# Will this change to a Trainium2 kernel pass its check?

The kernel runs 3 model parts in a row (pe, gru, lumina) on the 8 cores of one Trainium2 chip. It is written with Tile and Bass and kept as a source tree under src/, which a build step joins into one file. The check builds it, runs it in the instruction-level simulator with the race detector on, and compares the outputs with a reference. The source before the change passes.

## The change

~~~diff
--- a/src/common/softmax.py
+++ b/src/common/softmax.py
@@ -1,10 +1,12 @@
 from src.common.names import ACT, AXIS, P
 class Pass:
     def __init__(self, banks):
-        self.banks, self.count, self.written, self.read = banks, 0, {}, {}
+        self.banks, self.count, self.written, self.read, self.before = banks, 0, {}, {}, None
     def take(self, k):
         u = self.count
         self.count += 1
+        if u == 0 and self.before:
+            k.pe.after(*self.before)
         if u >= len(self.banks):
             k.pe.after(*self.read[u - len(self.banks)])
         return u, self.banks[u % len(self.banks)]
--- a/src/pe/attention.py
+++ b/src/pe/attention.py
@@ -63,18 +63,23 @@
     if h == 1:
         k.pool.after(k.dve, s.divided[job])
         k.x.scatter(f"mix{j}", sb.pe_mixall[:, :, own : own + each], sb.pe_mix[:, :, own : own + each])
-def begin(k, p):
+def begin(k, p, n):
     s = State()
     s.maxes = [call for job in JOBS for call in max_units(k, s, job)]
-    p.turns[1, 0].hold(k.pe)
+    for t in (0, 1):
+        p.turns[t, 1].hold(k.pe)
+    p.turns[0, 0].hold(k.pe)
     k.pe.after(k.pool, p.blank)
-    for which in range(2):
-        k.pe.after(k.act, p.raw[2, which])
+    k.pe.after(k.act, n.copied[TILES - 1])
+    early, s.max_ring = s.max_ring, softmax.Pass(BANKS_MAX[:1])
     for _ in range(4):
         s.maxes.pop(0)()
+    early.before, s.max_ring = s.max_ring.read[3], early
     return s
 def run(k, p, s):
     p.turns[2, 1].hold(k.pe)
+    for which in range(2):
+        k.pe.after(k.act, p.raw[2, which])
     tables.use(k, tables.ATTENTION)
     maxes = s.maxes
     units = [unit for job in JOBS for unit in units_of(job)]
--- a/src/pe/first.py
+++ b/src/pe/first.py
@@ -1,56 +1,105 @@
 from src.common import banks, rope, tables
 from src.pe import attention, norm, project
 from src.pe.config import CHUNKS, TILES, by_block
-PRODUCTS = {5: 0, 9: 1, 11: 2}
-ANGLES = {6: 0, 8: 1, 10: 2}
-ROTATE = {9: 0, 11: 1, 13: 2}
-IDLE = {2: 10, 3: 3, 4: 3, 5: 3, 10: 2}
+IDLE = {0: 10, 1: 3, 2: 3, 3: 3}
 def blank(k):
     nc, sb = k.nc, k.sb
     k.pool.chain(nc.gpsimd.memset(sb.pe_va[:, :, 64:192], 1.0))
     k.pool.chain(nc.gpsimd.memset(sb.pe_qa[64:128, :, :], 0.0))
     return k.pool.chain(nc.gpsimd.memset(sb.pe_ka[64:128, :, :], 1.0))
+class First:
+    def __init__(self, k, loads):
+        self.k, self.loads, self.n, self.p = k, loads, norm.Norm(), project.Chunks()
+        self.angles, self.marks, self.tables = rope.Tables(k.sb.pe_angx, project.BANK_SPARE), {}, {}
+    def stats(self, *tiles):
+        for t in tiles:
+            norm.stats(self.k, self.n, t, self.loads.x[t])
+            norm.rows(self.k, self.n, t)
+    def scale(self, t):
+        norm.scale(self.k, self.n, t)
+    def turn(self, t):
+        norm.turn(self.k, self.n, t, banks.of("tile"), project.BANK_SPARE, IDLE.get(t, 0))
+    def fold(self):
+        self.scaled, self.bias = project.fold(self.k, self.loads.qkv, self.loads.early)
+    def ready(self, i):
+        self.k.pe.after(self.k.act, self.n.copied[min(4 * i + 3, TILES - 1)])
+        self.k.pe.after(self.k.dve, self.scaled)
+    def product(self, i, which):
+        project.product(self.k, self.p, i, CHUNKS[i], which)
+    def value_product(self, i):
+        self.marks[i] = project.value_product(self.k, self.p, i, CHUNKS[i])
+    def values(self, i):
+        project.values(self.k, self.p, i, CHUNKS[i], self.marks[i], self.bias)
+    def spread(self, i):
+        sb, c = self.k.sb, CHUNKS[i]
+        self.loads.angles.done(self.k.pool)
+        self.make = self.angles.spread(self.k, [(sb.pe_angn[:, a, c[0] : c[0] + c[1]], by_block(out, c)) for a, out in enumerate((sb.pe_cosT, sb.pe_sinT))])
+    def table(self, i):
+        self.tables[i] = self.make()
+    def rotate(self, i, which, bank=None):
+        project.turn(self.k, self.p, i, CHUNKS[i], self.tables[i], which, bank)
 def run(k, loads):
-    sb = k.sb
-    n, p, marks = norm.Norm(), project.Chunks(), {}
-    angles = rope.Tables(sb.pe_angx, project.BANK_SPARE)
+    f = First(k, loads)
+    f.p.blank = blank(k)
     tables.use(k, tables.GATES)
     loads.consts.done(k.pe)
-    for t in range(TILES + 4):
-        if t < TILES:
-            norm.stats(k, n, t, loads.x[t])
-            norm.rows(k, n, t)
-        if 0 <= t - 1 < TILES:
-            norm.scale(k, n, t - 1)
-        if 0 <= t - 2 < TILES:
-            k.pe.after(k.act, angles.copied)
-            norm.turn(k, n, t - 2, banks.of("tile"), project.BANK_SPARE, IDLE.get(t, 0))
-        if t == 4:
-            scaled, bias = project.fold(k, loads.qkv, loads.early)
-        i = ANGLES.get(t)
-        if i is not None:
-            loads.angles.done(k.pool)
-            c = CHUNKS[i]
-            angles.add(k, [(sb.pe_angn[:, a, c[0] : c[0] + c[1]], by_block(out, c)) for a, out in enumerate((sb.pe_cosT, sb.pe_sinT))])
-        i = ROTATE.get(t)
-        if i is not None:
-            project.turn(k, p, i, CHUNKS[i], angles.copied, 1)
-            if i < 2:
-                project.turn(k, p, i, CHUNKS[i], angles.copied, 0)
-                project.values(k, p, i, CHUNKS[i], marks[i][2], bias)
-        i = PRODUCTS.get(t)
-        if i is not None:
-            marks[i] = project.products(k, p, i, CHUNKS[i], [(k.act, n.copied[t - 2]), (k.dve, scaled)])
-            project.raw(k, p, i, CHUNKS[i][3], marks[i])
-        if t == 8:
-            p.blank = blank(k)
-        if t == 12:
-            s = attention.begin(k, p)
-    k.norms, p.last, p.angles = n, marks[2][2], angles.copied
+    f.stats(0, 1)
+    for t in range(3):
+        f.scale(t)
+        f.turn(t)
+        f.stats(t + 2)
+    f.scale(3)
+    f.fold()
+    f.turn(3)
+    f.stats(5)
+    f.scale(4)
+    f.ready(0)
+    f.product(0, 1)
+    f.turn(4)
+    f.product(0, 0)
+    f.stats(6)
+    f.scale(5)
+    f.turn(5)
+    f.value_product(0)
+    f.stats(7)
+    f.scale(6)
+    f.turn(6)
+    f.spread(0)
+    f.stats(8)
+    f.scale(7)
+    f.turn(7)
+    f.table(0)
+    f.stats(9)
+    f.spread(1)
+    f.scale(8)
+    f.ready(1)
+    f.product(1, 1)
+    f.turn(8)
+    f.scale(9)
+    f.product(1, 0)
+    f.rotate(0, 1)
+    f.turn(9)
+    f.rotate(0, 0)
+    f.value_product(1)
+    f.values(0)
+    f.table(1)
+    f.spread(2)
+    f.rotate(1, 1)
+    f.ready(2)
+    f.product(2, 1)
+    s = attention.begin(k, f.p, f.n)
+    f.product(2, 0)
+    f.table(2)
+    f.rotate(1, 0)
+    f.values(1)
+    f.value_product(2)
+    f.rotate(2, 1)
+    p = f.p
+    k.norms, p.last, p.angles = f.n, f.marks[2], f.tables[2]
     def rest():
         k.pe.after(k.act, k.act.n)
-        project.turn(k, p, 2, CHUNKS[2], angles.copied, 0, project.BANK_SPARE)
-        project.values(k, p, 2, CHUNKS[2], marks[2][2], bias)
+        f.rotate(2, 0, project.BANK_SPARE)
+        f.values(2)
     p.rest = rest
     return p, s
 
--- a/src/pe/plan.py
+++ b/src/pe/plan.py
@@ -11,7 +11,7 @@
     ("pe_x", X_TILES, (P, 10, 1024), BF, "start", "qkv"),
     ("pe_hT", A0, (P, 8, 1280), BF, "start", "qkv"),
     ("pe_hn", W_DN + 32768, (P, 4, 1024), BF, "start", "qkv"),
-    ("pe_qb", A0 + 24576, (P, 2, 512), BF, "start", "qkv"),
+    ("pe_qb", A0 + 20736, (P, 2, 2, 512), BF, "start", "qkv"),
     ("pe_t1", A0 + 26624, (P, 2, 512), BF, "start", "qkv"),
     ("pe_t2", W_DN + 40960, (P, 2, 512), BF, "start", "qkv"),
     ("pe_cvb", A0 + 28672, (P, P), F32, "start", "qkv"),
--- a/src/pe/project.py
+++ b/src/pe/project.py
@@ -29,41 +29,34 @@
 class Chunks:
     def __init__(self):
         self.raw, self.turns, self.values = {}, {}, {}
-def products(k, s, i, chunk, ready):
+def product(k, s, i, chunk, which):
     nc, sb = k.nc, k.sb
     _, _, t0, n, _, _ = chunk
-    for line, mark in ready:
-        k.pe.after(line, mark)
-    marks = {}
-    for which, bank in ((1, BANK_K), (0, BANK_Q)):
-        ps = sb.bank(bank)[:, 0:n]
-        k.pe.after(k.act, s.raw.get((i - 1, which)))
-        for c in range(KC):
-            inst = nc.tensor.matmul(ps, lhsT=sb.w_qkv[:, which, c], rhs=sb.pe_hT[:, c, t0 : t0 + n], start=(c == 0), stop=(c == KC - 1))
-        marks[which] = k.pe.mark(inst)
+    ps = sb.bank((BANK_Q, BANK_K)[which])[:, 0:n]
+    k.pe.after(k.act, s.raw.get((i - 1, which)))
+    for c in range(KC):
+        inst = nc.tensor.matmul(ps, lhsT=sb.w_qkv[:, which, c], rhs=sb.pe_hT[:, c, t0 : t0 + n], start=(c == 0), stop=(c == KC - 1))
+    k.act.after(k.pe, k.pe.mark(inst))
+    before = s.turns.get((i - 2, which))
+    k.act.after(k.dve, before.raw if before else None)
+    s.raw[i, which] = k.act.mark(nc.scalar.activation(out=sb.pe_qb[:, i % 2, which, 0:n], in_=ps, func=ACT.Identity, bias=sb.v_cqk[:, which : which + 1], scale=1.0))
+def value_product(k, s, i, chunk):
+    nc, sb = k.nc, k.sb
+    _, _, t0, n, _, _ = chunk
     ps = sb.bank(BANK_V)[:, 0:n]
     k.pe.after(k.dve, s.values.get(i - 1))
     for t in range(n // P):
         for c in range(KC):
             at = t0 + t * P
             inst = nc.tensor.matmul(ps[:, t * P : (t + 1) * P], lhsT=sb.pe_hT[:, c, at : at + P], rhs=sb.w_qkv[:, 2, c], start=(c == 0), stop=(c == KC - 1))
-    marks[2] = k.pe.mark(inst)
-    return marks
-def raw(k, s, i, n, marks):
-    for which, bank in ((1, BANK_K), (0, BANK_Q)):
-        k.act.after(k.pe, marks[which])
-        before = s.turns.get((i - 1, which))
-        k.act.after(k.dve, before.raw if before else None)
-        s.raw[i, which] = k.act.mark(
-            k.nc.scalar.activation(out=k.sb.pe_qb[:, which, 0:n], in_=k.sb.bank(bank)[:, 0:n], func=ACT.Identity, bias=k.sb.v_cqk[:, which : which + 1], scale=1.0)
-        )
+    return k.pe.mark(inst)
 def turn(k, s, i, chunk, tables, which, bank=None):
     sb = k.sb
     _, _, t0, n, _, _ = chunk
     cols, dst = slice(t0, t0 + n), (sb.pe_qa, sb.pe_ka)[which]
     k.dve.after(k.act, tables)
     before, t1, t2 = s.turns.get((i - 1, which)), sb.pe_t1[:, which, 0:n], sb.pe_t2[:, which, 0:n]
-    mark = rope.products(k, sb.pe_qb[:, which, 0:n], (k.act, s.raw[i, which]), sb.pe_cosT[:, cols], sb.pe_sinT[:, cols], t1, t2, before.turned if before else None)
+    mark = rope.products(k, sb.pe_qb[:, i % 2, which, 0:n], (k.act, s.raw[i, which]), sb.pe_cosT[:, cols], sb.pe_sinT[:, cols], t1, t2, before.turned if before else None)
     if before:
         before.hold(k.pe)
     outs = [(slice(0, 64), dst[0:64, 0, cols], k.act), (slice(64, 128), dst[0:64, 1, cols], k.act)]
~~~

## Review

The diff splits products in src/pe/project.py into product and value_product, moves pe_qb to A0 + 20736 with two halves, and reorders src/pe/first.py. This look starts from the hunk in project.py: which banks do BANK_Q, BANK_K, BANK_V and BANK_SPARE name, and which waits do turn, values and fold set on the PE, ACT and DVE lines?

~~~text
$ cat -n src/pe/project.py | sed -n '1,80p'
1	from src.common import banks, rope
2	from src.common.names import ACT, ALU, P
3	from src.pe.config import KC
4	BANK_Q, BANK_K, BANKS_TURN, BANK_V, BANK_SPARE = (banks.of(n) for n in ("q", "k", "pair", "v", "spare"))
5	def fold(k, weights, early):
6	    nc, sb = k.nc, k.sb
7	    weights.done(k.pe)
8	    early.done(k.pe)
9	    ps, pv = sb.bank(BANK_Q), sb.bank(BANK_K)[:, 0:P]
10	    for i in range(2):
11	        for c in range(KC):
12	            nc.tensor.matmul(ps[:, i : i + 1], lhsT=sb.w_qkv[:, i, c], rhs=sb.v_ba[:, c : c + 1], start=(c == 0), stop=False)
13	        inst = nc.tensor.matmul(ps[:, i : i + 1], lhsT=sb.v_bqkv[:, i], rhs=sb.k_ones[0:1, 0:1], start=False, stop=True)
14	    qk = k.pe.mark(inst)
15	    for c in range(KC):
16	        nc.tensor.matmul(pv, lhsT=sb.v_ba[:, c : c + 1].broadcast_to([P, P]), rhs=sb.w_qkv[:, 2, c], start=(c == 0), stop=False)
17	    v = k.pe.mark(nc.tensor.matmul(pv, lhsT=sb.k_ones[0:1, :], rhs=sb.v_bqkv[:, 2], start=False, stop=True))
18	    early.done(k.dve)
19	    gains = k.dve.mark(nc.vector.tensor_copy(sb.v_gaf[:, :], sb.v_ga[:, :]))
20	    k.dve.after(k.pe, qk)
21	    nc.vector.tensor_copy(sb.v_cqk[:, :], ps[:, 0:2])
22	    k.act.after(k.pe, v)
23	    bias = k.act.mark(nc.scalar.copy(sb.pe_cvb[:, :], pv))
24	    k.dve.after(k.pe, v)
25	    k.dve.after(k.dve, gains)
26	    for c in range(KC):
27	        inst = nc.vector.tensor_scalar_mul(sb.w_qkv[:, :, c], sb.w_qkv[:, :, c], sb.v_gaf[:, c : c + 1])
28	    return k.dve.mark(inst), bias
29	class Chunks:
30	    def __init__(self):
31	        self.raw, self.turns, self.values = {}, {}, {}
32	def products(k, s, i, chunk, ready):
33	    nc, sb = k.nc, k.sb
34	    _, _, t0, n, _, _ = chunk
35	    for line, mark in ready:
36	        k.pe.after(line, mark)
37	    marks = {}
38	    for which, bank in ((1, BANK_K), (0, BANK_Q)):
39	        ps = sb.bank(bank)[:, 0:n]
40	        k.pe.after(k.act, s.raw.get((i - 1, which)))
41	        for c in range(KC):
42	            inst = nc.tensor.matmul(ps, lhsT=sb.w_qkv[:, which, c], rhs=sb.pe_hT[:, c, t0 : t0 + n], start=(c == 0), stop=(c == KC - 1))
43	        marks[which] = k.pe.mark(inst)
44	    ps = sb.bank(BANK_V)[:, 0:n]
45	    k.pe.after(k.dve, s.values.get(i - 1))
46	    for t in range(n // P):
47	        for c in range(KC):
48	            at = t0 + t * P
49	            inst = nc.tensor.matmul(ps[:, t * P : (t + 1) * P], lhsT=sb.pe_hT[:, c, at : at + P], rhs=sb.w_qkv[:, 2, c], start=(c == 0), stop=(c == KC - 1))
50	    marks[2] = k.pe.mark(inst)
51	    return marks
52	def raw(k, s, i, n, marks):
53	    for which, bank in ((1, BANK_K), (0, BANK_Q)):
54	        k.act.after(k.pe, marks[which])
55	        before = s.turns.get((i - 1, which))
56	        k.act.after(k.dve, before.raw if before else None)
57	        s.raw[i, which] = k.act.mark(
58	            k.nc.scalar.activation(out=k.sb.pe_qb[:, which, 0:n], in_=k.sb.bank(bank)[:, 0:n], func=ACT.Identity, bias=k.sb.v_cqk[:, which : which + 1], scale=1.0)
59	        )
60	def turn(k, s, i, chunk, tables, which, bank=None):
61	    sb = k.sb
62	    _, _, t0, n, _, _ = chunk
63	    cols, dst = slice(t0, t0 + n), (sb.pe_qa, sb.pe_ka)[which]
64	    k.dve.after(k.act, tables)
65	    before, t1, t2 = s.turns.get((i - 1, which)), sb.pe_t1[:, which, 0:n], sb.pe_t2[:, which, 0:n]
66	    mark = rope.products(k, sb.pe_qb[:, which, 0:n], (k.act, s.raw[i, which]), sb.pe_cosT[:, cols], sb.pe_sinT[:, cols], t1, t2, before.turned if before else None)
67	    if before:
68	        before.hold(k.pe)
69	    outs = [(slice(0, 64), dst[0:64, 0, cols], k.act), (slice(64, 128), dst[0:64, 1, cols], k.act)]
70	    s.turns[i, which] = rope.add(k, mark, BANKS_TURN[which] if bank is None else bank, n, t1, t2, outs)
71	def values(k, s, i, chunk, mark, bias):
72	    nc, sb = k.nc, k.sb
73	    _, _, t0, n, _, _ = chunk
74	    ps = sb.bank(BANK_V)[:, 0:n].rearrange("p (t f) -> p t f", f=P)
75	    a, tiles = t0 // P, n // P
76	    k.dve.after(k.pe, mark)
77	    k.dve.after(k.act, bias)
78	    for h, at in ((0, 0), (1, 192)):
79	        add = sb.pe_cvb[:, 64 * h : 64 * h + 64].unsqueeze(1).broadcast_to([P, tiles, 64])
80	        inst = nc.vector.tensor_tensor(out=sb.pe_va[:, a : a + tiles, at : at + 64], in0=ps[:, :, 64 * h : 64 * h + 64], in1=add, op=ALU.add)
~~~

Project.py lines 9 and 22 to 26 show fold using BANK_Q and BANK_K, and lines 74 to 77 show values reading BANK_V with waits on PE mark and ACT bias. The bank numbers come from banks.of, imported on line 1. Which bank numbers do q, k, pair, v, spare and tile get, and do any coincide?

~~~text
$ cat -n src/common/banks.py | sed -n '1,40p'
1	from src.common.stages import STAGES
2	ROWS = (
3	    ("tile", (0, 1), "start", "qkv", ()),
4	    ("q", (2,), "start", "qkv", ()),
5	    ("k", (3,), "start", "qkv", ()),
6	    ("pair", (4, 5), "start", "qkv", ()),
7	    ("v", (6,), "start", "qkv", ()),
8	    ("spare", (7,), "start", "qkv", ()),
9	    ("max", (0, 1, 2, 3), "qkv", "att", ("tile", "q", "k")),
10	    ("score", (4, 5), "att", "att", ()),
11	    ("out", (6, 7), "att", "att", ()),
12	    ("own", (2, 3), "wo", "wo", ()),
13	    ("wo", (0, 1, 2, 3), "wo", "wo", ("own",)),
14	    ("norm", (4, 5), "wo", "wo", ()),
15	    ("mod", (7,), "wo", "up", ()),
16	    ("warm_wo", (6,), "wo", "wo", ()),
17	    ("up", (0, 1, 2, 3, 6, 7, 4, 5), "up", "up", ("mod",)),
18	    ("down", (0, 1, 2, 3), "down", "down", ()),
19	    ("rows0", (4, 7), "gru_out", "gru_out", ()),
20	    ("gate_rx", (0, 1), "gru", "gru", ()),
21	    ("gate_z", (2, 3), "gru", "gru", ()),
22	    ("gate_h", (4,), "gru", "gru", ()),
23	    ("state", (5, 6), "down", "gru", ()),
24	    ("warm_gru", (7,), "gru", "gru", ()),
25	    ("shift", (7, 3), "gru", "gru", ("gate_z", "warm_gru")),
26	    ("angles", (1,), "gru", "gru", ("gate_rx",)),
27	    ("late", (1, 3), "gru", "gru_out", ("gate_rx", "gate_z", "shift", "angles")),
28	    ("norm_x", (0, 2), "gru_out", "l_in", ()),
29	    ("rows1_late", (5,), "gru_out", "l_in", ()),
30	    ("warm_in", (3,), "l_in", "l_in", ()),
31	    ("pack", (0, 1, 2), "l_qkv", "l_qkv", ()),
32	    ("mean", (3, 4, 5), "l_qkv", "l_qkv", ()),
33	    ("l_v", (6, 7), "l_qkv", "l_qkv", ()),
34	    ("l_score", (0, 1, 2), "l_att", "l_att", ()),
35	    ("l_max", (3, 4, 5), "l_att", "l_att", ()),
36	    ("l_out", (3, 4, 5), "l_att", "l_att", ("l_max",)),
37	    ("l_row", (6, 7), "l_att", "l_att", ()),
38	    ("warm_att", (7,), "l_att", "l_att", ("l_row",)),
39	    ("early", (7,), "l_att", "l_att", ("l_row", "warm_att")),
40	    ("part", (0, 1, 2, 6), "l_wo", "l_wo", ()),
~~~

The diff calls begin(k, p, n) in src/pe/attention.py with a one-entry softmax.Pass over BANKS_MAX[:1] and three holds in place of one. This look starts from that hunk: what are BANKS_MAX, JOBS and max_units, what does maxes.pop issue, and what else touches s.max_ring afterwards?

~~~text
$ cat -n src/pe/attention.py | sed -n '1,80p'
1	from src.common import banks, softmax, tables
2	from src.common.names import AXIS, P
3	from src.pe.config import CHUNKS, SCALE, TILES
4	PIECES = ((0, 640), (640, 640))
5	BANKS_MAX, BANKS_SCORE, BANKS_OUT = banks.of("max")[::2], banks.of("score"), banks.of("out")
6	JOBS = [(j, h) for j in range(len(CHUNKS)) for h in range(2)]
7	LEAD = 1
8	LATER = (1, 3)
9	class State:
10	    def __init__(self):
11	        self.max_ring, self.score_ring = softmax.Pass(BANKS_MAX), softmax.Pass(BANKS_SCORE)
12	        self.rows, self.scored, self.weighed, self.inverse, self.divided = {}, {}, {}, {}, {}
13	def max_units(k, s, job):
14	    sb, nc = k.sb, k.nc
15	    j, h = job
16	    _, _, t0, n, _, _ = CHUNKS[j]
17	    tiles = n // P
18	    def unit(t, i):
19	        k0, width = PIECES[i]
20	        softmax.max_unit(k, s.max_ring, sb.pe_qa[:, h, t0 + t * P : t0 + (t + 1) * P], sb.pe_ka[:, h], k0, width, sb.pe_m2[:, h, t, i : i + 1])
21	    def finish():
22	        m = sb.pe_m1[:, h, 0:tiles]
23	        k.dve.after(*s.max_ring.read[s.max_ring.count - 1])
24	        mark = k.dve.mark(nc.vector.reduce_max(out=m, in_=sb.pe_m2[:, h, 0:tiles], axis=AXIS.X))
25	        s.rows[job] = softmax.max_rows(k, m, mark, tiles, s.max_ring, sb.pe_qa[64:65, h, t0 : t0 + n], k.dve)
26	    return [lambda t=t, i=i: unit(t, i) for i in range(2) for t in range(tiles)] + [finish]
27	def units_of(job):
28	    tiles = 512 // CHUNKS[job[0]][3]
29	    return [(job, t, tiles) for t in range(0, TILES, tiles)]
30	def score(k, s, job, t, tiles):
31	    sb, (j, h) = k.sb, job
32	    _, _, t0, n, _, _ = CHUNKS[j]
33	    probs = (sb.pe_PT0, sb.pe_PT1)[h]
34	    if t == 0:
35	        k.pe.after(k.dve, s.rows[job])
36	    free = (k.pe, s.weighed.get((j - 1, h, t + tiles - 1)))
37	    keys = [sb.pe_ka[:, h, u * P : (u + 1) * P] for u in range(t, t + tiles)]
38	    s.scored[job, t] = softmax.score_unit(k, s.score_ring, sb.pe_qa[:, h, t0 : t0 + n], keys, n, SCALE, probs[:, t : t + tiles, 0:n], free)
39	def value(k, s, job, t, tiles):
40	    sb, (j, h) = k.sb, job
41	    n = CHUNKS[j][3]
42	    probs = (sb.pe_PT0, sb.pe_PT1)[h]
43	    if t == 0:
44	        k.pe.after(k.dve, s.divided.get((j - 1, h)))
45	    for u in range(t, t + tiles):
46	        s.weighed[j, h, u] = softmax.value_unit(k, sb.bank(BANKS_OUT[h])[:, 0:n], sb.pe_va[:, u, h * P : h * P + P], probs[:, u, 0:n], s.scored[job, t], u == 0, u == TILES - 1)
47	def invert(k, s, job):
48	    sb, (j, h) = k.sb, job
49	    n = CHUNKS[j][3]
50	    mine, sums = softmax.halves(h == 1)
51	    k.act.after(k.pe, s.weighed[j, h, TILES - 1])
52	    k.act.after(k.dve, s.divided.get((j - 1, h)))
53	    k.act.chain(softmax.log(k, sb.pe_ln[mine, 0:n], sb.bank(BANKS_OUT[h])[sums, 0:n]))
54	    s.inverse[job] = k.act.mark(softmax.inverse(k, sb.pe_rl[mine, 0:n], sb.pe_ln[mine, 0:n]))
55	def divide(k, s, job):
56	    sb, (j, h) = k.sb, job
57	    _, _, _, n, each, own = CHUNKS[j]
58	    mine = softmax.halves(h == 1)[0]
59	    src = sb.bank(BANKS_OUT[h])[mine, 0:n].rearrange("p (c w) -> p c w", w=each)
60	    rec = sb.pe_rl[mine, 0:n].rearrange("p (c w) -> p c w", w=each)
61	    k.dve.after(k.act, s.inverse[job])
62	    s.divided[job] = k.dve.mark(k.nc.vector.tensor_mul(sb.pe_mix[mine, :, own : own + each], src, rec))
63	    if h == 1:
64	        k.pool.after(k.dve, s.divided[job])
65	        k.x.scatter(f"mix{j}", sb.pe_mixall[:, :, own : own + each], sb.pe_mix[:, :, own : own + each])
66	def begin(k, p):
67	    s = State()
68	    s.maxes = [call for job in JOBS for call in max_units(k, s, job)]
69	    p.turns[1, 0].hold(k.pe)
70	    k.pe.after(k.pool, p.blank)
71	    for which in range(2):
72	        k.pe.after(k.act, p.raw[2, which])
73	    for _ in range(4):
74	        s.maxes.pop(0)()
75	    return s
76	def run(k, p, s):
77	    p.turns[2, 1].hold(k.pe)
78	    tables.use(k, tables.ATTENTION)
79	    maxes = s.maxes
80	    units = [unit for job in JOBS for unit in units_of(job)]
~~~

Banks.py gives tile 0 and 1, q 2, k 3, pair 4 and 5, v 6, spare 7: distinct, except max 0 to 3. Attention.py lines 69 to 72 hold turns[1, 0], blank and raw[2]. Open hazards: BANK_V, since value_product(1) stands before values(0); banks 0 to 3; spare; pe_qb bytes; lost turn holds. Which mark do lines 80 onward of values store, and when?

~~~text
$ cat -n src/pe/project.py | sed -n '71,95p'
71	def values(k, s, i, chunk, mark, bias):
72	    nc, sb = k.nc, k.sb
73	    _, _, t0, n, _, _ = chunk
74	    ps = sb.bank(BANK_V)[:, 0:n].rearrange("p (t f) -> p t f", f=P)
75	    a, tiles = t0 // P, n // P
76	    k.dve.after(k.pe, mark)
77	    k.dve.after(k.act, bias)
78	    for h, at in ((0, 0), (1, 192)):
79	        add = sb.pe_cvb[:, 64 * h : 64 * h + 64].unsqueeze(1).broadcast_to([P, tiles, 64])
80	        inst = nc.vector.tensor_tensor(out=sb.pe_va[:, a : a + tiles, at : at + 64], in0=ps[:, :, 64 * h : 64 * h + 64], in1=add, op=ALU.add)
81	    s.values[i] = k.dve.mark(inst)
~~~

The first.py hunk calls Tables.spread and make, while src/common/rope.py is unchanged by the diff, and attention.begin uses hold, read and take. Which lines of src define spread, hold, after, mark and chain, and where is the order between engines kept?

~~~text
$ grep -rnE 'def (spread|add|products|hold|after|mark|chain|bank|of|take|max_unit|max_rows|turn|stats|rows|scale)\b|\.copied|p\.last|p\.angles|p\.rest|\.angles\b' src
src/pe/first.py:26:            k.pe.after(k.act, angles.copied)
src/pe/first.py:32:            loads.angles.done(k.pool)
src/pe/first.py:37:            project.turn(k, p, i, CHUNKS[i], angles.copied, 1)
src/pe/first.py:39:                project.turn(k, p, i, CHUNKS[i], angles.copied, 0)
src/pe/first.py:43:            marks[i] = project.products(k, p, i, CHUNKS[i], [(k.act, n.copied[t - 2]), (k.dve, scaled)])
src/pe/first.py:49:    k.norms, p.last, p.angles = n, marks[2][2], angles.copied
src/pe/first.py:52:        project.turn(k, p, 2, CHUNKS[2], angles.copied, 0, project.BANK_SPARE)
src/pe/first.py:54:    p.rest = rest
src/pe/norm.py:7:        self.stats, self.roots, self.rows, self.turned, self.copied = {}, {}, {}, {}, {}
src/pe/norm.py:8:def stats(k, s, t, x_batch):
src/pe/norm.py:16:def rows(k, s, t):
src/pe/norm.py:22:def scale(k, s, t):
src/pe/norm.py:30:def turn(k, s, t, banks, spare, idle):
src/pe/norm.py:35:    k.pe.after(k.act, s.copied.get(t - 2))
src/pe/norm.py:42:    s.copied[t] = k.act.mark(nc.scalar.copy(dst, ps.rearrange("p k (c b) -> p k c b", b=16)))
src/pe/layer.py:14:        self.angles, self.own = Batch(tc, "angles"), Batch(tc, "own")
src/pe/layer.py:22:    load.angles(k, loads.angles)
src/pe/layer.py:32:    k.pe.after(k.act, projected.angles)
src/pe/mlp.py:53:    def turn(self, chunks):
src/pe/project.py:32:def products(k, s, i, chunk, ready):
src/pe/project.py:60:def turn(k, s, i, chunk, tables, which, bank=None):
src/pe/attention.py:84:    p.rest()
src/gru/output.py:19:    def add(self, g, i):
src/gru/output.py:36:def rows(k, x, mark, bank, out, line):
src/gru/layer.py:46:    def rows(self):
src/gru/state.py:33:def turn(k, g, s, zh, new, between):
src/gru/steps.py:31:def products(k, g, s):
src/common/arena.py:31:    def bank(self, first, count=1):
src/common/banks.py:60:def of(name):
src/common/lines.py:7:    def mark(self, inst):
src/common/lines.py:11:    def chain(self, inst):
src/common/lines.py:15:    def after(self, line, value):
src/common/rope.py:4:        self.wide, self.bank, self.turned, self.copied = wide, bank, 0, 0
src/common/rope.py:5:    def add(self, k, jobs):
src/common/rope.py:7:    def spread(self, k, jobs):
src/common/rope.py:16:    def turn(self, k, jobs, spread):
src/common/rope.py:19:        k.pe.after(k.act, self.copied)
src/common/rope.py:29:            self.copied = k.act.mark(nc.scalar.copy(out, cols.rearrange("p (t c b) -> p t c b", c=8, b=16)))
src/common/rope.py:30:        return self.copied
src/common/rope.py:34:    def hold(self, line):
(52 lines in all)
~~~

Values stores its DVE mark only at project.py line 81, so value_product(1), emitted before values(0), gets no mark from it. The grep shows rope.py lines 7 and 34 define spread and hold. In rope.py, which engines read and write in spread, turn, products and add, and does anything there order PE after the DVE's reads of BANK_V?

~~~text
$ cat -n src/common/rope.py | sed -n '1,70p'
1	from src.common.names import P
2	class Tables:
3	    def __init__(self, wide, bank):
4	        self.wide, self.bank, self.turned, self.copied = wide, bank, 0, 0
5	    def add(self, k, jobs):
6	        self.spread(k, jobs)()
7	    def spread(self, k, jobs):
8	        nc, sb = k.nc, k.sb
9	        k.pool.after(k.pe, self.turned)
10	        for i, (angles, _) in enumerate(jobs):
11	            n = angles.shape[1]
12	            for h in range(2):
13	                src = angles.unsqueeze(3).broadcast_to([P, n, 32, 2])
14	                spread = k.pool.mark(nc.gpsimd.tensor_copy(self.wide[:, 4 * i : 4 * i + n, h], src))
15	        return lambda: self.turn(k, jobs, spread)
16	    def turn(self, k, jobs, spread):
17	        nc, sb = k.nc, k.sb
18	        k.pe.after(k.pool, spread)
19	        k.pe.after(k.act, self.copied)
20	        ps = sb.bank_bf(self.bank)
21	        for i, (angles, _) in enumerate(jobs):
22	            for t in range(angles.shape[1]):
23	                src = self.wide[:, 4 * i + t].rearrange("p h i two -> p (h i two)")
24	                inst = nc.tensor.transpose(ps[:, (4 * i + t) * P : (4 * i + t + 1) * P], src, sb.k_ident[:, :])
25	        self.turned = k.pe.mark(inst)
26	        k.act.after(k.pe, self.turned)
27	        for i, (angles, out) in enumerate(jobs):
28	            cols = ps[:, 4 * i * P : (4 * i + angles.shape[1]) * P]
29	            self.copied = k.act.mark(nc.scalar.copy(out, cols.rearrange("p (t c b) -> p t c b", c=8, b=16)))
30	        return self.copied
31	class Turn:
32	    def __init__(self, raw, turned, read):
33	        self.raw, self.turned, self.read = raw, turned, read
34	    def hold(self, line):
35	        for pair in self.read:
36	            line.after(*pair)
37	def products(k, raw, raw_mark, cos, sin, t1, t2, free):
38	    k.dve.after(*raw_mark)
39	    k.dve.after(k.pe, free)
40	    k.nc.vector.tensor_mul(t1, raw, cos)
41	    return k.dve.mark(k.nc.vector.tensor_mul(t2, raw, sin))
42	def add(k, mark, bank, n, t1, t2, outs):
43	    nc, sb = k.nc, k.sb
44	    ps = sb.bank(bank)[:, 0:n]
45	    k.pe.after(k.dve, mark)
46	    nc.tensor.matmul(ps, lhsT=sb.k_ident[:, :], rhs=t1, start=True, stop=False)
47	    turned = k.pe.mark(nc.tensor.matmul(ps, lhsT=sb.k_turn[:, :], rhs=t2, start=False, stop=True))
48	    read = []
49	    for rows, dst, line in outs:
50	        line.after(k.pe, turned)
51	        read.append((line, line.mark((nc.scalar.copy if line is k.act else nc.vector.tensor_copy)(dst, ps[rows]))))
52	    return Turn(mark, turned, read)
~~~

The grep points to src/common/lines.py lines 7 to 15 for mark, chain and after. The fate of BANK_V hangs on them: what does after do with a value of None, does any line order accesses by itself, and are the marks counted on one semaphore per engine?

~~~text
$ cat -n src/common/lines.py | sed -n '1,60p'
1	class Line:
2	    def __init__(self, tc, engine, name):
3	        self.e, self.name = engine, name
4	        self.sem = tc.alloc_semaphore(f"line_{name}")
5	        self.n = 0
6	        self.seen = {}
7	    def mark(self, inst):
8	        inst.then_inc(self.sem, 1)
9	        self.n += 1
10	        return self.n
11	    def chain(self, inst):
12	        value = self.mark(inst)
13	        self.after(self, value)
14	        return value
15	    def after(self, line, value):
16	        if value and self.seen.get(line.name, 0) < value:
17	            self.e.wait_ge(line.sem, value)
18	            self.seen[line.name] = value
19	class Batch:
20	    def __init__(self, tc, name):
21	        self.name, self.sem, self.n = name, tc.alloc_semaphore(f"batch_{name}"), 0
22	    def load(self, engine, out, in_):
23	        engine.dma_start(out=out, in_=in_).then_inc(self.sem, 16)
24	        self.n += 16
25	        return self
26	    def done(self, line):
27	        if line.seen.get(self.name, 0) < self.n:
28	            line.e.wait_ge(self.sem, self.n)
29	            line.seen[self.name] = self.n
~~~

The diff moves pe_qb to A0 + 20736 with shape (P, 2, 2, 512) in BF, and the grep shows norm.turn waiting on copied. Which tiles does src/pe/plan.py place near A0 + 20736 to A0 + 24832, and in which stages do they live?

~~~text
$ cat -n src/pe/plan.py | sed -n '1,60p'
1	from src.common.names import BF, F32, P
2	W_QKV, W_O, W_UP, W_DN, A0 = 4096, 10240, 26624, 92160, 157696
3	X_TILES = W_DN + 45056
4	DN_HEAD = 16
5	ROWS = (
6	    ("w_qkv", W_QKV, (P, 3, 8, P), BF, "start", "qkv"),
7	    ("w_o", W_O, (P, 8, 1024), BF, "start", "wo"),
8	    ("w_up", W_UP, (P, 8, 8, 512), BF, "start", "up"),
9	    ("w_dn", W_DN, (P, DN_HEAD, 1024), BF, "start", "down"),
10	    ("w_dn_tail", W_DN + DN_HEAD * 2048, (P, 32 - DN_HEAD, 1024), BF, "att", "down"),
11	    ("pe_x", X_TILES, (P, 10, 1024), BF, "start", "qkv"),
12	    ("pe_hT", A0, (P, 8, 1280), BF, "start", "qkv"),
13	    ("pe_hn", W_DN + 32768, (P, 4, 1024), BF, "start", "qkv"),
14	    ("pe_qb", A0 + 24576, (P, 2, 512), BF, "start", "qkv"),
15	    ("pe_t1", A0 + 26624, (P, 2, 512), BF, "start", "qkv"),
16	    ("pe_t2", W_DN + 40960, (P, 2, 512), BF, "start", "qkv"),
17	    ("pe_cvb", A0 + 28672, (P, P), F32, "start", "qkv"),
18	    ("pe_qa", A0 + 29184, (P, 2, 1280), BF, "start", "att"),
19	    ("pe_ka", A0 + 34304, (P, 2, 1280), BF, "start", "att"),
20	    ("pe_va", A0 + 39424, (P, 10, 256), BF, "start", "att"),
21	    ("pe_cosT", A0 + 44544, (P, 1280), BF, "start", "qkv"),
22	    ("pe_sinT", A0 + 47104, (P, 1280), BF, "start", "qkv"),
23	    ("pe_mixall", A0 + 49664, (P, 8, 160), BF, "start", "wo"),
24	    ("v_bqkv", A0 + 53504, (1, 3, P), BF, "start", "qkv"),
25	    ("pe_angn", A0 + 52224, (P, 2, 10, 32), BF, "start", "qkv"),
26	    ("pe_angx", W_DN + 43008, (P, 8, 2, 32, 2), BF, "start", "qkv"),
27	    ("pe_PT0", A0, (P, 10, 512), BF, "att", "att"),
28	    ("pe_PT1", A0 + 10240, (P, 10, 512), BF, "att", "att"),
29	    ("pe_m2", A0 + 20480, (P, 2, 4, 2), F32, "att", "att"),
30	    ("pe_m1", A0 + 20608, (P, 2, 4), BF, "att", "att"),
31	    ("pe_ln", A0 + 20672, (P, 512), F32, "att", "att"),
32	    ("pe_rl", A0 + 22720, (P, 512), F32, "att", "att"),
33	    ("pe_mix", A0 + 24768, (P, 8, 160), BF, "att", "wo"),
34	    ("pe_xo", A0 + 44544, (P, 2, 1024), BF, "att", "att"),
35	    ("pe_xT", A0 + 52224, (P, 8, 160), BF, "att", "wo"),
36	    ("pe_x2", A0, (P, 8, 160), F32, "wo", "down"),
37	    ("pe_x2b", A0 + 5120, (P, 8, 160), BF, "wo", "wo"),
38	    ("pe_c", A0 + 7680, (P, 8, 160), F32, "wo", "wo"),
39	    ("pe_sq", A0 + 12800, (P, 8, 160), BF, "wo", "wo"),
40	    ("pe_h2", A0 + 15360, (P, 8, 160), BF, "wo", "up"),
41	    ("pe_rstd", A0 + 17920, (P, 2, 160), F32, "wo", "wo"),
42	    ("pe_hid", A0 + 29184, (P, 32, 160), BF, "up", "down"),
43	    ("pe_y0", A0 + 19200, (P, 8, 160), BF, "down", "l_att"),
44	    ("pe_y0n", A0 + 21760, (P, 2, 1024), BF, "down", "l_qkv"),
45	)
~~~

The grep shows norm.py line 35 as the wait of turn on copied and line 42 as the ACT copy, while the changed first.py drops the wait on angles.copied before norm.turn. What do stats, rows, scale and turn wait for, and does turn write the spare bank when idle is 0?

~~~text
$ cat -n src/pe/norm.py | sed -n '1,50p'
1	from src.common import consts
2	from src.common.warm import warm
3	from src.common.names import ALU
4	from src.pe.config import CHUNKS, EPS, KC
5	class Norm:
6	    def __init__(self):
7	        self.stats, self.roots, self.rows, self.turned, self.copied = {}, {}, {}, {}, {}
8	def stats(k, s, t, x_batch):
9	    nc, sb, slot = k.nc, k.sb, t % 3
10	    x = sb.pe_x[:, t]
11	    x_batch.done(k.dve)
12	    nc.vector.bn_stats(sb.v_st[:, slot, 0], x[:, 0:512])
13	    m = k.dve.mark(nc.vector.bn_stats(sb.v_st[:, slot, 1], x[:, 512:1024]))
14	    k.dve.after(k.dve, m)
15	    s.stats[t] = k.dve.mark(nc.vector.bn_aggr(sb.v_mv[:, slot], sb.v_st[:, slot].rearrange("p a b -> p (a b)")))
16	def rows(k, s, t):
17	    nc, sb, slot = k.nc, k.sb, t % 3
18	    rs = sb.v_rs[:, slot : slot + 1]
19	    k.pool.after(k.dve, s.stats[t])
20	    k.pool.chain(nc.gpsimd.tensor_scalar_add(rs, sb.v_mv[:, slot, 1:2], EPS))
21	    s.roots[t] = k.pool.mark(consts.inverse_root(k, rs, 1))
22	def scale(k, s, t):
23	    nc, sb, slot = k.nc, k.sb, t % 3
24	    k.dve.after(k.pool, s.roots[t])
25	    k.dve.after(k.dve, s.stats[t])
26	    k.dve.after(k.pe, s.turned.get(t - 4))
27	    s.rows[t] = k.dve.mark(
28	        nc.vector.tensor_scalar(out=sb.pe_hn[:, t % 4], in0=sb.pe_x[:, t], scalar1=sb.v_mv[:, slot, 0:1], scalar2=sb.v_rs[:, slot : slot + 1], op0=ALU.subtract, op1=ALU.mult)
29	    )
30	def turn(k, s, t, banks, spare, idle):
31	    nc, sb, bank = k.nc, k.sb, banks[t % 2]
32	    ps = sb.bank_bf(bank).rearrange("p (k t) -> p k t", k=KC)
33	    warm(k, spare, idle)
34	    k.pe.after(k.dve, s.rows[t])
35	    k.pe.after(k.act, s.copied.get(t - 2))
36	    for c in range(KC):
37	        inst = nc.tensor.transpose(ps[:, c], sb.pe_hn[:, t % 4, c:1024:KC], sb.k_ident[:, :])
38	    s.turned[t] = k.pe.mark(inst)
39	    first, blocks, at, n, _, _ = CHUNKS[min(t // 4, 2)]
40	    dst = sb.pe_hT[:, :, at : at + n].rearrange("p k (c i b) -> p k i c b", c=8, i=blocks)[:, :, t - first]
41	    k.act.after(k.pe, s.turned[t])
42	    s.copied[t] = k.act.mark(nc.scalar.copy(dst, ps.rearrange("p k (c b) -> p k c b", b=16)))
~~~

Lines.py 15 to 18: after skips None, and only explicit wait_ge calls appear. Plan.py: pe_hT ends at A0 + 20480, being 8 x 1280 x 2 bytes; new pe_qb spans A0 + 20736 to 24832, clear of pe_t1. The grep put bank at arena.py line 31: does the arena hand out raw PSUM, or something that Tile orders itself?

~~~text
$ cat -n src/common/arena.py | sed -n '1,60p'
1	from src.common.names import BF, F32, P
2	from src.common.stages import STAGES
3	FIRST, END = 16512, 229344
4	BANK = 512
5	WIDTH = {BF: 2, F32: 4}
6	def row_bytes(shape, dtype):
7	    n = WIDTH[dtype]
8	    for d in shape[1:]:
9	        n *= d
10	    return n
11	def clash(a, b):
12	    (_, at_a, shape_a, type_a, from_a, to_a), (_, at_b, shape_b, type_b, from_b, to_b) = a, b
13	    bytes_meet = at_a < at_b + row_bytes(shape_b, type_b) and at_b < at_a + row_bytes(shape_a, type_a)
14	    stage = STAGES.index
15	    return bytes_meet and stage(from_a) <= stage(to_b) and stage(from_b) <= stage(to_a)
16	class Arena:
17	    def __init__(self, nc, rows):
18	        self.rows = list(rows)
19	        for i, a in enumerate(self.rows):
20	            assert a[1] % 32 == 0 and FIRST + a[1] + row_bytes(a[2], a[3]) <= END, a
21	            for b in self.rows[:i]:
22	                assert not clash(a, b), (a, b)
23	        self._whole = {}
24	        for name, at, shape, dtype, _, _ in self.rows:
25	            self._whole[name] = nc.alloc_sbuf_tensor_at(name, list(shape), dtype, offset=FIRST + at)
26	            setattr(self, name, self._whole[name])
27	        self._psum = nc.alloc_psum_tensor("psum_banks", [P, 8 * BANK], F32)
28	    def whole(self, names):
29	        shapes = {name: shape for name, _, shape, _, _, _ in self.rows}
30	        return [*(self._whole[n][tuple(slice(None) for _ in shapes[n])] for n in names), self._psum[:, :]]
31	    def bank(self, first, count=1):
32	        return self._psum[:, first * BANK : (first + count) * BANK]
33	    def bank_bf(self, first, count=1):
34	        return self.bank(first, count).bitcast(BF)
~~~

Norm.py lines 30 to 42: only warm uses the spare bank and tile banks wait on copied. What are CHUNKS and TILES in src/pe/config.py, named by the import lines of first.py and norm.py?

~~~text
$ grep -rnE . src/pe/config.py
1:from src.common.names import CORES, P
2:TOKENS, WIDTH, HIDDEN = 1280, 1024, 4096
3:KC = WIDTH // P
4:TILES = TOKENS // P
5:OWN = TOKENS // CORES
6:EPS = 1e-5
7:SCALE = 0.125
8:CHUNKS = ((0, 4, 0, 512, 64, 0), (4, 4, 512, 512, 64, 64), (8, 2, 1024, 256, 32, 128))
9:def by_block(ap, chunk):
10:    _, blocks, at, n, _, _ = chunk
11:    return ap[:, at : at + n].rearrange("p (c i b) -> p i c b", c=CORES, i=blocks)
~~~

Nothing printed so far shows whether the race detector watches PSUM and how it judges order between engines. The open question for BANK_V is the name of the failure. Which lines of lib/concourse speak of races on memory or on PSUM?

~~~text
$ grep -rnE '[Rr]ace.?(detect|cond)|detect_race|[Dd]ata race' lib/concourse
(library or docs, not printed)
~~~

Arena.py lines 27 to 34 show bank as a slice of one PSUM tensor; config.py line 8 gives chunks 0 and 1 n = 512. In lib/concourse/bass.py the parameter detect_race_conditions is True by default; how the detector treats PSUM was not shown. Open: pe_qb against tile rows outside src/pe/plan.py, and softmax.max_unit, unread. Does the run report the unordered access to BANK_V?

## Verdict

1. The change splits products and emits value_product(1) before values(0) in first.run.
2. Before, products(1) ran at t = 9 after project.turn and values of chunk 0 in the same step, so k.pe.after(k.dve, s.values.get(i - 1)) (project.py 45) found the mark of line 81.
3. Now s.values.get(0) is None; Line.after (lines.py 16) skips it. PE rewrites bank 6 (banks.py 7), 512 F32 columns (config.py 8), while DVE reads the same columns (project.py 74-80). The DVE waits on PE marks[0] and ACT bias. PE's latest earlier DVE wait, in rope.add line 45, is on the products of rotate(0, 0), issued before values(0). Neither side orders the other: fires.
4. pe_qb, A0 + 20736 to 24832, misses pe_hT (ends 20480) and pe_t1 (26624) in plan.py; pe_m2 ends at 20544. Rows outside plan.py: unread, open; an overlap in both bytes and stages would trip arena.py 22.
5. qb halves: chunk 2 waits on turns[0, which].raw, already set. Closed.
6. Early maxes use bank pair 0, 1, begin holds copied[9]; bank pair 2, 3 waits for raw[2] in run. Holds are on ACT (project.py 69), in order. max_unit is unread: likely sound, open.
7. Spare: table transposes wait on copied (rope.py 19); warm comes earlier on PE. Waits name marks already issued, so a deadlock is unlikely.
Step 3 weighs most: data race.

Forecast: data race.

## The check

~~~text
tile_stack_pe_gru_lumina.py: 47 modules, 2032 lines
E   concourse.bass_interp.WorkerRaceCondition: Worker process crashed during simulation: 1 (exit code 1), 2 (exit code 1), 3 (exit code 1), 4 (exit code 1), 5 (exit code 1), 6 (exit code 1), 7 (exit code 1), 8 (exit code 1)
E   Worker 1 raised bass_rust.PsumBankConflict: PSUM bank conflict (core 0): PE WRITE(psum_banks) and the earlier DVE READ(psum_banks) both use PSUM bank 6, partitions 0-31, and nothing orders them: the earlier instruction is DVE instruction #56 and engine PE is only synchronized with DVE instructions through #54. Two engines may not access one 2048-byte PSUM bank within the same 32-partition quadrant at the same time, reads included and whether or not their bytes overlap (here partitions 0-127 on DVE and 0-127 on PE): the bank is one single-ported RAM per partition and the hardware does not arbitrate. On trn2 the NEFF runs to completion and NRT reports TRAINIUM_NC_ERROR_TYPE_PSUM_COLLISION (NRT_EXEC_COMPLETED_WITH_ERR, code 1004), a colliding read can return corrupted data and a colliding Activation or DVE write is mostly dropped; measured for every pairing of a PE write, an Activation read or write and a DVE read or write in one block, clean across quadrants and across banks. Order the two with a semaphore wait, or put them on different banks. (neuron-cc's scheduler fences such pai
E   Prior Instruction I-753 : DVE TensorTensor out=[dt.bfloat16@timed_kernel/pe_va_131_set+192:[[2560, 128], [256, 4], [1, 64]]] in=[dt.float32@psum_banks_set+3136:[[4096, 128], [128, 4], [1, 64]], dt.float32@timed_kernel/pe_cvb_128_set+64:[[128, 128], [0, 4], [1, 64]]] op=AluOpType.add  update:S[line_dve]++1 layer=timed_kernel
E   Current Instruction I-719 :  PE Matmult out=[dt.float32@psum_banks_set+3072:[[4096, 128], [1, 128]]] in=[dt.bfloat16@timed_kernel/w_qkv_117_set+2048:[[3072, 128], [1, 128]], dt.bfloat16@timed_kernel/pe_hT_123_set+512:[[10240, 128], [1, 128]]] start_tensor_calc=True stop_tensor_calc=False tile_size=(128, 128) tile_position=(0, 0)  layer=timed_kernel
E   Prior READ AP: PhysicalAccessPattern(ap=[[4096, 128], [128, 4], [1, 64]], offset=3136, dtype=dt.float32, dynamic_ap_info=None, memref='psum_banks', memsetref='psum_banks_set', shape_register=None, bass_ap=None)
E   Current WRITE AP: PhysicalAccessPattern(ap=[[4096, 128], [1, 128]], offset=3072, dtype=dt.float32, dynamic_ap_info=None, memref='psum_banks', memsetref='psum_banks_set', shape_register=None, bass_ap=None)
E   Prior Instruction Traceback:
E     File "test_sim_stack_pe_gru_lumina.py", line 1161, in test_tile_stack_pe_gru_lumina
E       _rtest()
E     File "test_sim_stack_pe_gru_lumina.py", line 867, in test_tile_stack_pe_gru_lumina
E       _ret = tile_stack_pe_gru_lumina_kernel(tc, ins, outs)
E     File "src/main.py:36, in tile_stack_pe_gru_lumina_kernel
E       schedule__run(k)
E     File "src/schedule.py:15, in schedule__run
E       schedule__stages(k)
E     File "src/schedule.py:20, in schedule__stages
E       y, entry, angles = pe_layer__run(k)
E     File "src/pe/layer.py:31, in pe_layer__run
E       projected, s = pe_first__run(k, loads)
E     File "src/pe/first.py:84, in pe_first__run
E       f.values(0)
E     File "src/pe/first.py:32, in values
E       pe_project__values(self.k, self.p, i, pe_config__CHUNKS[i], self.marks[i], self.bias)
E     File "src/pe/project.py:73, in pe_project__values
E       inst = nc.vector.tensor_tensor(out=sb.pe_va[:, a : a + tiles, at : at + 64], in0=ps[:, :, 64 * h : 64 * h + 64], in1=add, op=common_names__ALU.add)
E   Current Instruction Traceback:
E     File "test_sim_stack_pe_gru_lumina.py", line 1161, in test_tile_stack_pe_gru_lumina
E       _rtest()
E     File "test_sim_stack_pe_gru_lumina.py", line 867, in test_tile_stack_pe_gru_lumina
E       _ret = tile_stack_pe_gru_lumina_kernel(tc, ins, outs)
E     File "src/main.py:36, in tile_stack_pe_gru_lumina_kernel
E       schedule__run(k)
E     File "src/schedule.py:15, in schedule__run
E       schedule__stages(k)
E     File "src/schedule.py:20, in schedule__stages
E       y, entry, angles = pe_layer__run(k)
E     File "src/pe/layer.py:31, in pe_layer__run
E       projected, s = pe_first__run(k, loads)
E     File "src/pe/first.py:83, in pe_first__run
E       f.value_product(1)
...
E       self.marks[i] = pe_project__value_product(self.k, self.p, i, pe_config__CHUNKS[i])
E     File "src/pe/project.py:51, in pe_project__value_product
E       inst = nc.tensor.matmul(ps[:, t * common_names__P : (t + 1) * common_names__P], lhsT=sb.pe_hT[:, c, at : at + common_names__P], rhs=sb.w_qkv[:, 2, c], start=(c == 0), stop=(c == pe_config__KC - 1))
E   (The other workers' errors are in this exception's `raised`, and on stderr.)
1 failed
~~~

## Finding the cause

The run reports it: PE I-719 at first.py line 83 writes PSUM bank 6 while DVE I-753 at first.py line 84 reads it, PE being synchronized with DVE only through #54. In the changed first.py, what stands around lines 83 and 84, and do values(1) and value_product(2) stand in the safe order?

~~~text
$ cat -n src/pe/first.py | sed -n '40,108p'
40	        project.turn(self.k, self.p, i, CHUNKS[i], self.tables[i], which, bank)
41	def run(k, loads):
42	    f = First(k, loads)
43	    f.p.blank = blank(k)
44	    tables.use(k, tables.GATES)
45	    loads.consts.done(k.pe)
46	    f.stats(0, 1)
47	    for t in range(3):
48	        f.scale(t)
49	        f.turn(t)
50	        f.stats(t + 2)
51	    f.scale(3)
52	    f.fold()
53	    f.turn(3)
54	    f.stats(5)
55	    f.scale(4)
56	    f.ready(0)
57	    f.product(0, 1)
58	    f.turn(4)
59	    f.product(0, 0)
60	    f.stats(6)
61	    f.scale(5)
62	    f.turn(5)
63	    f.value_product(0)
64	    f.stats(7)
65	    f.scale(6)
66	    f.turn(6)
67	    f.spread(0)
68	    f.stats(8)
69	    f.scale(7)
70	    f.turn(7)
71	    f.table(0)
72	    f.stats(9)
73	    f.spread(1)
74	    f.scale(8)
75	    f.ready(1)
76	    f.product(1, 1)
77	    f.turn(8)
78	    f.scale(9)
79	    f.product(1, 0)
80	    f.rotate(0, 1)
81	    f.turn(9)
82	    f.rotate(0, 0)
83	    f.value_product(1)
84	    f.values(0)
85	    f.table(1)
86	    f.spread(2)
87	    f.rotate(1, 1)
88	    f.ready(2)
89	    f.product(2, 1)
90	    s = attention.begin(k, f.p, f.n)
91	    f.product(2, 0)
92	    f.table(2)
93	    f.rotate(1, 0)
94	    f.values(1)
95	    f.value_product(2)
96	    f.rotate(2, 1)
97	    p = f.p
98	    k.norms, p.last, p.angles = f.n, f.marks[2], f.tables[2]
99	    def rest():
100	        k.pe.after(k.act, k.act.n)
101	        f.rotate(2, 0, project.BANK_SPARE)
102	        f.values(2)
103	    p.rest = rest
104	    return p, s
~~~

The crash says nothing of the softmax hazard that stayed open: max_unit with the one-entry ring. The diff's hunk is in src/common/softmax.py. Which engine reads the two banks in max_unit, what does read hold, and does max_rows take from the same ring?

~~~text
$ cat -n src/common/softmax.py | sed -n '1,55p'
1	from src.common.names import ACT, AXIS, P
2	class Pass:
3	    def __init__(self, banks):
4	        self.banks, self.count, self.written, self.read, self.before = banks, 0, {}, {}, None
5	    def take(self, k):
6	        u = self.count
7	        self.count += 1
8	        if u == 0 and self.before:
9	            k.pe.after(*self.before)
10	        if u >= len(self.banks):
11	            k.pe.after(*self.read[u - len(self.banks)])
12	        return u, self.banks[u % len(self.banks)]
13	def max_unit(k, ring, q, keys, k0, n, out):
14	    nc = k.nc
15	    u, bank = ring.take(k)
16	    ps = k.sb.bank(bank, 2)
17	    for at in range(0, n, 512):
18	        m = min(512, n - at)
19	        inst = nc.tensor.matmul(ps[:, at : at + m], lhsT=q, rhs=keys[:, k0 + at : k0 + at + m], start=True, stop=True)
20	    ring.written[u] = k.pe.mark(inst)
21	    k.dve.after(k.pe, ring.written[u])
22	    ring.read[u] = (k.dve, k.dve.mark(nc.vector.reduce_max(out=out, in_=ps[:, 0:n], axis=AXIS.X)))
23	def max_rows(k, m, mark, count, ring, q_row, copier):
24	    nc = k.nc
25	    u, bank = ring.take(k)
26	    ps = k.sb.bank(bank)[64:65, 0 : count * P]
27	    k.pe.after(k.dve, mark)
28	    for i in range(count):
29	        inst = nc.tensor.matmul(ps[:, i * P : (i + 1) * P], lhsT=m[:, i : i + 1], rhs=k.sb.k_minus[:, :], start=True, stop=True)
30	    ring.written[u] = k.pe.mark(inst)
31	    copier.after(k.pe, ring.written[u])
32	    copy = nc.scalar.copy if copier is k.act else nc.vector.tensor_copy
33	    ring.read[u] = (copier, copier.mark(copy(q_row, ps)))
34	    return ring.read[u][1]
35	def score_unit(k, ring, q, keys, n, scale, probs, probs_free):
36	    nc = k.nc
37	    u, bank = ring.take(k)
38	    ps = k.sb.bank(bank)[:, 0 : len(keys) * n].rearrange("p (t n) -> p t n", n=n)
39	    for t, tile in enumerate(keys):
40	        inst = nc.tensor.matmul(ps[:, t], lhsT=tile, rhs=q, start=True, stop=True)
41	    ring.written[u] = k.pe.mark(inst)
42	    k.act.after(k.pe, ring.written[u])
43	    k.act.after(*probs_free)
44	    ring.read[u] = (k.act, k.act.mark(nc.scalar.activation(out=probs, in_=ps, func=ACT.Exp, scale=scale)))
45	    return ring.read[u][1]
46	def value_unit(k, out, values, probs, probs_mark, first, last):
47	    k.pe.after(k.act, probs_mark)
48	    return k.pe.mark(k.nc.tensor.matmul(out, lhsT=values, rhs=probs, start=first, stop=last))
49	def halves(odd):
50	    return (slice(64, 128), slice(0, 64)) if odd else (slice(0, 64), slice(64, 128))
51	def log(k, out, sums):
52	    return k.nc.scalar.activation(out=out, in_=sums, func=ACT.Ln)
53	def inverse(k, out, logs):
54	    return k.nc.scalar.activation(out=out, in_=logs, func=ACT.Exp, scale=-1.0)
~~~

The diff moves the waits for raw[2] into attention.run, and earlier output printed that function only to line 80, with p.rest() at line 84. In what order do run's remaining lines issue rest, the remaining maxima, scores and values, and which waits guard banks 2 to 7 there?

~~~text
$ cat -n src/pe/attention.py | sed -n '66,125p'
66	def begin(k, p, n):
67	    s = State()
68	    s.maxes = [call for job in JOBS for call in max_units(k, s, job)]
69	    for t in (0, 1):
70	        p.turns[t, 1].hold(k.pe)
71	    p.turns[0, 0].hold(k.pe)
72	    k.pe.after(k.pool, p.blank)
73	    k.pe.after(k.act, n.copied[TILES - 1])
74	    early, s.max_ring = s.max_ring, softmax.Pass(BANKS_MAX[:1])
75	    for _ in range(4):
76	        s.maxes.pop(0)()
77	    early.before, s.max_ring = s.max_ring.read[3], early
78	    return s
79	def run(k, p, s):
80	    p.turns[2, 1].hold(k.pe)
81	    for which in range(2):
82	        k.pe.after(k.act, p.raw[2, which])
83	    tables.use(k, tables.ATTENTION)
84	    maxes = s.maxes
85	    units = [unit for job in JOBS for unit in units_of(job)]
86	    later = {}
87	    for _ in range(9 - 4):
88	        maxes.pop(0)()
89	    p.rest()
90	    for _ in range(LEAD):
91	        maxes.pop(0)()
92	    for i in range(len(units) + 2 + LATER[-1]):
93	        if i < len(units):
94	            score(k, s, *units[i])
95	        if maxes:
96	            maxes.pop(0)()
97	        if 2 <= i < len(units) + 2:
98	            job, t, tiles = units[i - 2]
99	            k.pe.after(k.dve, p.values[2] if t + tiles > 8 else None)
100	            value(k, s, job, t, tiles)
101	            if t + tiles == TILES:
102	                later[i + LATER[0]] = lambda job=job: invert(k, s, job)
103	                later[i + LATER[1]] = lambda job=job: divide(k, s, job)
104	        if i in later:
105	            later[i]()
106	    return s
~~~

Max_unit reads on DVE, and max_rows takes from the same ring; run holds raw[2] on PE before any ring unit on banks 2 and 3, so those banks are closed. The diff sets p.last and p.angles from f.marks[2] and f.tables[2]. Which loads or stages in src/pe/layer.py wait on p.last and p.angles, and which memory do they release?

~~~text
$ cat -n src/pe/layer.py | sed -n '1,65p'
1	from src.common import banks, consts, tables, vectors
2	from src.common.lines import Batch
3	from src.common.warm import warm
4	from src.gru import layer as gru_layer
5	from src.lumina import layer as lumina_layer
6	from src.lumina import load as lumina_load
7	from src.lumina import mod
8	from src.pe import attention, first, load, mlp, output, project
9	from src.pe.config import TILES
10	class Loads:
11	    def __init__(self, k):
12	        tc = k.tc
13	        self.early, self.late, self.consts, self.qkv = (Batch(tc, n) for n in ("early", "late", "consts", "qkv"))
14	        self.angles, self.own = Batch(tc, "angles"), Batch(tc, "own")
15	        self.x = [Batch(tc, f"x{t}") for t in range(TILES)]
16	def start(k):
17	    loads = Loads(k)
18	    load.x_tiles(k, loads.x)
19	    consts.load(k, loads.consts)
20	    load.projection_weights(k, loads.qkv)
21	    vectors.load_early(k, loads.early)
22	    load.angles(k, loads.angles)
23	    vectors.load_late(k, loads.late)
24	    return loads
25	def run(k):
26	    nc, sb = k.nc, k.sb
27	    loads = start(k)
28	    loads.x[TILES - 1].done(k.sp)
29	    for key, out, in_ in (*load.output_weights(k), *load.up_weights(k), *load.down_weights(k)[:4]):
30	        k.stream.push(key, out, in_)
31	    projected, s = first.run(k, loads)
32	    k.pe.after(k.act, projected.angles)
33	    k.cols = vectors.turn(k, loads.late, project.BANK_SPARE)
34	    silu = mod.condition(k, (k.pool, k.cols))
35	    attention.run(k, projected, s)
36	    k.sp.after(k.pe, projected.turns[2, 0].turned)
37	    k.sp.after(k.dve, projected.turns[2, 0].raw)
38	    load.own_rows(k, loads.own)
39	    for key, out, in_ in (*load.down_weights(k)[4:], *lumina_load.mod_weights(k)[:1]):
40	        k.stream.push(key, out, in_)
41	    warm(k, attention.BANKS_SCORE[1], 12)
42	    mod_loads = lumina_load.mod_weights(k)
43	    k.x.arrived(k.sp, "mix2")
44	    for (key, out, in_), free in zip(mod_loads[1:3], ((k.pe, s.weighed[2, 1, 9]), (k.dve, s.divided[2, 1]))):
45	        k.stream.push(key, out, in_, [free])
46	    x_mark = output.own_transposed(k, loads.own, (s.max_ring.read[s.max_ring.count - 1],) * 2)
47	    k.stream.push(*mod_loads[3], [(k.dve, x_mark)])
48	    def idle(i):
49	        if i == 0:
50	            k.pe.after(k.dve, s.divided[2, 1])
51	            mod.columns(k, silu, (6, 7))
52	            warm(k, banks.of("warm_wo"), 4)
53	        else:
54	            k.mod = mod.columns(k, silu, (0, 1, 2, 3, 4, 5, 8))
55	            warm(k, banks.of("warm_wo"), 4)
56	    h2 = output.run(k, x_mark, s, idle)
57	    tables.use(k, tables.GELU)
58	    act, x2_mark = mlp.up(k, h2, (mod.BANK, mod.send(k, k.mod, h2)))
59	    tables.use(k, tables.GATES)
60	    for line in (k.act, k.dve):
61	        k.x.departed(line, k.x.sent)
62	    gru_layer.prefetch(k, lumina_load.projection_weights(k))
63	    lumina_layer.prefetch_early(k)
64	    k.gains = mod.gains(k)
65	    entry = gru_layer.Entry(k, gru_layer.small_loads(k, [(k.pe, k.wo_done)]))
~~~

The same diff lines store f.n in k.norms and a mark in p.last, while the older grep, cut at 40 of 52 lines, did not list their readers. Which lines of src read k.norms, projected.last, or the tiles pe_qb, pe_hT and w_dn_tail?

~~~text
$ grep -rnE 'norms|\.last\b|w_dn_tail|pe_qb|pe_hT|\.begin\(|projected' src
src/main.py:19:        self.up_done, self.wo_done, self.down_done, self.cols, self.mod, self.norms, self.send_free = {}, 0, 0, 0, 0, None, 0
src/pe/first.py:90:    s = attention.begin(k, f.p, f.n)
src/pe/first.py:98:    k.norms, p.last, p.angles = f.n, f.marks[2], f.tables[2]
src/pe/norm.py:40:    dst = sb.pe_hT[:, :, at : at + n].rearrange("p k (c i b) -> p k i c b", c=8, i=blocks)[:, :, t - first]
src/pe/layer.py:31:    projected, s = first.run(k, loads)
src/pe/layer.py:32:    k.pe.after(k.act, projected.angles)
src/pe/layer.py:35:    attention.run(k, projected, s)
src/pe/layer.py:36:    k.sp.after(k.pe, projected.turns[2, 0].turned)
src/pe/layer.py:37:    k.sp.after(k.dve, projected.turns[2, 0].raw)
src/pe/mlp.py:39:            w = sb.w_dn[:, j] if j < DN_HEAD else sb.w_dn_tail[:, j - DN_HEAD]
src/pe/project.py:38:        inst = nc.tensor.matmul(ps, lhsT=sb.w_qkv[:, which, c], rhs=sb.pe_hT[:, c, t0 : t0 + n], start=(c == 0), stop=(c == KC - 1))
src/pe/project.py:42:    s.raw[i, which] = k.act.mark(nc.scalar.activation(out=sb.pe_qb[:, i % 2, which, 0:n], in_=ps, func=ACT.Identity, bias=sb.v_cqk[:, which : which + 1], scale=1.0))
src/pe/project.py:51:            inst = nc.tensor.matmul(ps[:, t * P : (t + 1) * P], lhsT=sb.pe_hT[:, c, at : at + P], rhs=sb.w_qkv[:, 2, c], start=(c == 0), stop=(c == KC - 1))
src/pe/project.py:59:    mark = rope.products(k, sb.pe_qb[:, i % 2, which, 0:n], (k.act, s.raw[i, which]), sb.pe_cosT[:, cols], sb.pe_sinT[:, cols], t1, t2, before.turned if before else None)
src/pe/plan.py:10:    ("w_dn_tail", W_DN + DN_HEAD * 2048, (P, 32 - DN_HEAD, 1024), BF, "att", "down"),
src/pe/plan.py:12:    ("pe_hT", A0, (P, 8, 1280), BF, "start", "qkv"),
src/pe/plan.py:14:    ("pe_qb", A0 + 20736, (P, 2, 2, 512), BF, "start", "qkv"),
src/pe/load.py:31:        out.append((f"w_dn{g}", k.sb.w_dn_tail[:, at : at + 4], src[:, 4 * g : 4 * g + 4]))
src/gru/layer.py:22:        self.last = mark
src/gru/layer.py:32:    steps.run(k, g, entry.last, {0: start, 4: beside((angles, fold.shift)), 5: seed}, fills)
~~~

Layer.py lines 32 to 37 show PE waiting on projected.angles before the spare bank, and SP waiting on turns[2, 0] before later loads; the grep shows the assignment at first.py line 98 and no reader of p.last. The edit swaps first.py lines 83 and 84. Does the check then pass, or does another hazard show?

The message names PSUM bank 6 on core 0: PE I-719, the first write of value_product(1) (project.py 51), against DVE I-753, the addition of values(0) (project.py 73). The changed first.py issues value_product(1) on line 83 and values(0) on line 84. When line 83 runs, s.values holds no entry for 0, so k.pe.after(k.dve, s.values.get(i - 1)) gets None, which Line.after skips. PE is then synchronized with DVE only through #54, while the read is #56. The DVE addition and the next chunk's matmuls thus use one bank with no order. The diff's reordering in first.py set it off: before, values(0) was issued ahead of products(1).

~~~diff
--- a/src/pe/first.py
+++ b/src/pe/first.py
@@ -80,8 +80,8 @@
     f.rotate(0, 1)
     f.turn(9)
     f.rotate(0, 0)
+    f.values(0)
     f.value_product(1)
-    f.values(0)
     f.table(1)
     f.spread(2)
     f.rotate(1, 1)
~~~

With values(0) issued first, s.values[0] exists and PE waits for its DVE mark before rewriting bank 6. Chunk 2 already has that order on lines 94 and 95. The wait names an instruction issued earlier, so a cycle is unlikely. The check likely passes.

~~~text
tile_stack_pe_gru_lumina.py: 47 modules, 2032 lines
Relative error of output 0 in the simulator: 2.944e-03
Relative error of output 1 in the simulator: 4.073e-03
Relative error of output 2 in the simulator: 4.554e-03
1 passed
~~~

The fix was run again with one part left out at a time (lines of the changed kernel):
- src/pe/first.py:83: needed; without it: E   concourse.bass_interp.WorkerFailure: Worker process crashed during simulation: 1 (exit code 1), 2 (exit code 1), 3 (exit code 1), 4 (exit code 1), 5 (exit code 1), 6 (exit code 1), 7 (exit code 1)
- src/pe/first.py:84: needed; without it: E   concourse.bass_interp.WorkerRaceCondition: Worker process crashed during simulation: 1 (exit code 1), 2 (exit code 1), 3 (exit code 1), 4 (exit code 1), 5 (exit code 1), 6 (exit code 1), 7 (exit c

## Why

In the changed src/pe/first.py, value_product(1) on line 83 was issued before values(0) on line 84. At that point s.values had no entry for chunk 0, so k.pe.after(k.dve, s.values.get(i - 1)) in value_product received None, and Line.after in src/common/lines.py issued no wait. The run reported a PsumBankConflict on PSUM bank 6: PE was synchronized with DVE only through #54, while the DVE read of values(0) was #56. Swapping the two lines alone made the check pass, which isolates their order as the cause.

In these runs, the next chunk's value matmuls into bank 6 were ordered behind the DVE read when values of the previous chunk was issued first, and were reported as conflicting with it when the matmuls were issued first.

Read before the verdict: src/pe/project.py:1-80, src/common/banks.py:1-40, src/pe/attention.py:1-80, src/pe/project.py:71-95, src/common/rope.py:1-70, src/common/lines.py:1-60, src/pe/plan.py:1-60, src/pe/norm.py:1-50, src/common/arena.py:1-60.
